# Will this change to a Trainium2 kernel pass its check?

The kernel runs 3 model parts in a row (eva02, sana, gemma270) on the 8 cores of one Trainium2 chip. It is written with Tile and Bass and kept as a source tree under src/, which a build step joins into one file. The check builds it, runs it in the instruction-level simulator with the race detector on, and compares the outputs with a reference. The source before the change passes.

## The change

~~~diff
--- a/src/common/exchange.py
+++ b/src/common/exchange.py
@@ -58,6 +58,23 @@
         self.sent[name] = (here, ENGINES, None)
         m.named.append(whole)
         return there
+    def probe(self, name, *after):
+        m, g = self.m, self.m.nc.gpsimd
+        if not hasattr(self, "pl"):
+            self.pl = m.tc.alloc_semaphore("probe_here")
+            self.pn = 0
+        sems = [m.tc.alloc_semaphore(f"probe_{name}_{r}") for r in range(1, 8)]
+        self.probes = getattr(self, "probes", []) + sems
+        m.pool.wait(*after)
+        for arm in g.switch_core_id(n=ARMS):
+            rank = arm.logical % CORES
+            if rank:
+                pid_, rid_, mask_ = route_to_first(arm.logical)
+                g.remote_sem_update(sems[rank - 1], self.pl, pid_, rid_, mask_ & -mask_)
+            else:
+                g.sem_inc(self.pl, 1)
+        self.pn += 1
+        self.sent["probe"] = (self.pl, self.pn, None)
     def await_at_first(self, there, whole):
         m, s = self.m, self.m.nc.sync
         total = (CORES - 1) * ENGINES
@@ -67,6 +84,8 @@
     def pass_after(self, mark, whole):
         m, s = self.m, self.m.nc.sync
         m.sp.wait(mark)
+        for sem in getattr(self, "probes", []):
+            s.wait_ge(sem, (m.pid == 0) * 1)
         s.keepalive_nop([s.lower_ap(whole)])
         m.also[m.sp.mark(s.nop())] = [whole]
     def settle(self, *arrivals):
--- a/src/eva02/attend.py
+++ b/src/eva02/attend.py
@@ -87,6 +87,7 @@
     L.early_free = [L.v_done, L.products_at["q", 1][1]]
     m.stream.done("e_qkv", L.v_done)
     L.mixT_at = []
+    m.exchange.probe("t0", L.mix_at[0])
     for tile in range(1, TILES):
         s = 2 * tile
         if tile + 1 < TILES:
@@ -103,6 +104,8 @@
             peaks.half(m, L, tile + 2, 1)
         if tile + 1 < TILES:
             scores(m, L, s + 2)
+        if tile == 4:
+            m.exchange.probe("t4", L.p_free[(s + 1) % 3] if 0 else L.mix_at[3])
         if tile == 6:
             turn_mix(m, L, (0, 1, 2, 3, 4, 5), 4, m.dve)
         values(m, L, s + 1)
--- a/src/gemma270/layer.py
+++ b/src/gemma270/layer.py
@@ -6,6 +6,7 @@
     qkv.project(m, L)
     qkv.rotate(m, L)
     next(tail)
+    m.exchange.probe("y1", *y1_at)
     last_y1()
     attend.all_scores(m, L, lambda: qkv.factors(m, L))
     m.preload("Exp")
@@ -16,6 +17,7 @@
     qkv.scale_v(m, L)
     attend.values(m, L)
 def rest(m, L):
+    m.exchange.probe("mix2", L.mix_at)
     project.project(m, L)
     ffn.norm(m, L)
     m.preload("Gelu_apprx_tanh")
--- a/src/sana/layer.py
+++ b/src/sana/layer.py
@@ -2,12 +2,14 @@
 from src.sana import config as C, ffn, mix, norm_in, project, qkv
 def to_state(m, L, cols, rows, y0_at, beside_norm, beside_state):
     qkv.begin(m, rows, ("k", 2), ("v", 0))
+    m.exchange.probe("y0", *[at for _, at in y0_at])
     back = beside_norm()
     norm_in.turned(m, L, cols, y0_at)
     back()
     m.dve.mark(m.nc.vector.memset(L.part, 0.0))
     qkv.keys(m, L, rows)
     qkv.values(m, L, rows)
+    m.exchange.probe("state", L.part_at)
     mix.total(m, L, mix.trade(m, L))
     qkv.queries(m, L, cols)
     beside_state()
--- a/src/sana/project.py
+++ b/src/sana/project.py
@@ -37,5 +37,6 @@
     m.dve.wait(cols.ready)
     pieces = [((0, 1, 2, 3), 4, m.act), ((4, 5, 6, 7, 8), 5, m.dve)]
     L.h2T_at = turn.normalized(m, L.m2, L.x1, L.x1_at, L.z, L.hT, pieces, lambda k: cols.col("sana_g_m", k), lambda k: cols.col("sana_b_m", k))
+    m.exchange.probe("h2", *L.h2T_at.values())
     L.peer_at = m.exchange.to_peer("s_hT", L.hT_peer, L.hT, list(L.h2T_at.values()))
 
--- a/src/schedule.py
+++ b/src/schedule.py
@@ -62,6 +62,8 @@
         load_cache(m, G, "k", E.early_free)
         load_cache(m, G, "v", [], [0])
         m.sp.wait(hello)
+        m.exchange.probe("v0", G.kv_at["v", 0])
+        m.exchange.probe("mixT", *E.mixT_at)
         project.trade(m, E, rows, lambda: turn_keys((0, 1), (3, 6), m.dve, m.act)())
         scols.turn(4)
         gcols.turn(5)
~~~

## Review

The diff adds probe, pass_after waits and a sent["probe"] entry in src/common/exchange.py. How do the unchanged methods around these hunks use self.sent, ENGINES and remote updates, and what does settle wait on?

~~~text
$ cat -n src/common/exchange.py | sed -n '1,80p'
1	from concourse.replica_groups import get_cc_xor_peer_info, get_hbm_peer
2	from src.common.arena import FP32, WIDTH
3	ARMS, CORES = 128, 8
4	ENGINES = 8
5	def route_to_first(logical):
6	    peer = get_cc_xor_peer_info(logical, logical % CORES)
7	    mask, kept = peer.peer_dma_mask, 0
8	    for bit in range(16):
9	        if mask >> bit & 1 and kept.bit_count() < ENGINES:
10	            kept |= 1 << bit
11	    assert kept.bit_count() == ENGINES
12	    return peer.peer_pid, peer.peer_routing_id, kept
13	class Exchange:
14	    PAIR_ENGINES = 16
15	    def __init__(self, m):
16	        self.m = m
17	        self.at = 0
18	        self.sent = {}
19	    def box(self, name, shape, dtype):
20	        n = WIDTH[dtype]
21	        for d in shape[1:]:
22	            n *= d
23	        t = self.m.sbuf.place(name, shape, dtype, "mail", self.at)
24	        self.at += -(-n // 32) * 32
25	        return t
26	    def semaphores(self, name):
27	        return self.m.tc.alloc_semaphore(f"{name}_there"), self.m.tc.alloc_semaphore(f"{name}_here")
28	    def spread(self, name, out, in_, after, **pattern):
29	        m = self.m
30	        there, here = self.semaphores(name)
31	        m.pool.wait(*after)
32	        m.nc.gpsimd.remote_dma_broadcast_einops(out, in_, remote_sem=there, local_sem=here, **pattern)
33	        self.sent[name] = (here, m.nc.gpsimd.remote_dma_broadcast_local_sem_inc, None)
34	        return (there, 16, None)
35	    def hello(self, after):
36	        out = self.box("hello", [128, 8, 2], FP32)
37	        return self.spread("hello", out, self.m.const["zero"][:, 0:2], [after], repeat="R p c -> S p R c")
38	    def to_peer(self, name, out, in_, after):
39	        m, g = self.m, self.m.nc.gpsimd
40	        there, here = self.semaphores(name)
41	        m.pool.wait(*after)
42	        for arm in g.switch_core_id(n=ARMS):
43	            peer = get_hbm_peer(arm.pa)
44	            assert peer.peer_dma_mask.bit_count() == self.PAIR_ENGINES
45	            g.remote_dma(out, in_, there, here, peer.peer_pid, peer.peer_routing_id, peer.peer_dma_mask)
46	        self.sent[name] = (here, self.PAIR_ENGINES, None)
47	        return (there, self.PAIR_ENGINES, None)
48	    def to_first(self, name, whole, in_, after):
49	        m, g = self.m, self.m.nc.gpsimd
50	        there, here = self.semaphores(name)
51	        m.pool.wait(*after)
52	        for arm in g.switch_core_id(n=ARMS):
53	            rank = arm.logical % CORES
54	            if rank:
55	                g.remote_dma(whole[rank * 128 : (rank + 1) * 128, :], in_, there, here, *route_to_first(arm.logical))
56	            else:
57	                g.sem_inc(here, ENGINES)
58	        self.sent[name] = (here, ENGINES, None)
59	        m.named.append(whole)
60	        return there
61	    def await_at_first(self, there, whole):
62	        m, s = self.m, self.m.nc.sync
63	        total = (CORES - 1) * ENGINES
64	        s.wait_ge(there, (m.pid == 0) * total)
65	        s.clobber_nop([s.lower_ap(whole)])
66	        m.also[m.sp.mark(s.nop())] = [whole]
67	    def pass_after(self, mark, whole):
68	        m, s = self.m, self.m.nc.sync
69	        m.sp.wait(mark)
70	        s.keepalive_nop([s.lower_ap(whole)])
71	        m.also[m.sp.mark(s.nop())] = [whole]
72	    def settle(self, *arrivals):
73	        self.m.pool.wait(*self.sent.values(), *arrivals)
~~~

settle at exchange.py:73 waits in pool on each entry of self.sent; to_first at 48-60 sends from nonzero ranks, and pass_after at 67-71 waits on SP. The diff's schedule.py hunk waits for hello on SP. In which order does src/schedule.py issue hello, the layers holding probes, pass_after and settle?

~~~text
$ cat -n src/schedule.py | sed -n '38,112p'
38	    rows = consts.Rows(m, shelf, 2496)
39	    strided = consts.Strided(m, shelf, "eva02_g_a", "eva02_b_a")
40	    def turn_keys(groups, banks, *lanes):
41	        back = [cache.turn_keys(m, G, n, bank) for n, bank in zip(groups, banks)]
42	        return lambda: [write(lane) for write, lane in zip(back, lanes)]
43	    with m.section("eva02_sana"):
44	        consts.load(m, m.act)
45	        tokens.load_all(m, E, lambda: strided.load(m.sp))
46	        consts.build(m)
47	        for x in (cols, scols, gcols):
48	            x.clear()
49	        cols.load(m.sp)
50	        eva02.begin(m, E)
51	        eva02.fill(m, E)
52	        rows.clear()
53	        eva02.projections(m, E, cols, strided)
54	        hello = m.exchange.hello(E.arm_at["k", 1])
55	        attend.run(m, E)
56	        m.preload("Sqrt")
57	        small = [lambda: rows.load(m.sp, ROWS), lambda: scols.load(m.sp), lambda: gcols.load(m.sp), lambda: tokens.load_own(m, E)]
58	        for load, upto in zip(small, ("e_gate0", "e_up0", "e_gate1", "e_up1")):
59	            m.stream.issue(upto=upto)
60	            load()
61	        m.stream.issue(upto="e_up2")
62	        load_cache(m, G, "k", E.early_free)
63	        load_cache(m, G, "v", [], [0])
64	        m.sp.wait(hello)
65	        project.trade(m, E, rows, lambda: turn_keys((0, 1), (3, 6), m.dve, m.act)())
66	        scols.turn(4)
67	        gcols.turn(5)
68	        m.sp.wait(m.exchange.sent["mix"])
69	        m.stream.issue(upto="e_down3")
70	        take = lambda i, view, out, mark: norm_in.take(m, S, i, view, out, mark)
71	        at_end = lambda: sana_qkv.begin(m, rows, ("k", 0), ("k", 1))
72	        eva02.rest(m, E, cols, rows, take, lambda: turn_keys([2], [7], m.act), at_end)
73	        load_cache(m, G, "v", [E.own_free], [1])
74	        def beside_norm():
75	            there.append(m.exchange.to_first("y0", y0_all, E.y, [at for _, at in E.y_at]))
76	            return turn_keys((3, 8), (7, 6), m.act, m.act)
77	        there = []
78	        sana.to_state(m, S, scols, rows, E.y_at, beside_norm, lambda: gemma_tables.build(m, G, gcols))
79	        sana.from_state(m, S, scols, rows, lambda: turn_keys((4, 5, 6, 7), (7, 1, 2, 3), m.dve, m.dve, m.dve, m.dve))
80	        m.stream.issue()
81	    with tc.manual_schedule(engines={mybir.EngineType.SP}):
82	        last_layer(m, E, S, G, outs, there, y0_all, y1_all, rows)
83	def last_layer(m, E, S, G, outs, there, y0_all, y1_all, rows):
84	    nc, wait = m.nc, m.exchange
85	    with m.section("y0_there"):
86	        wait.await_at_first(there[0], y0_all)
87	    store(nc, m.pid, outs[0], y0_all, E.y)
88	    with m.section("gemma270_scores"):
89	        tail = sana.finish(m, S, rows)
90	        gemma.to_scores(m, G, tail, S.y_at, lambda: there.append(wait.to_first("y1", y1_all, S.y, S.y_at)))
91	    with m.section("y1_there"):
92	        wait.await_at_first(there[1], y1_all)
93	    store(nc, m.pid, outs[1], y1_all, S.y, 0, 80)
94	    with m.section("gemma270_values"):
95	        gemma.from_scores(m, G)
96	    with m.section("gemma270_rest"):
97	        gemma.rest(m, G)
98	        wait.settle()
99	    with m.section("tokens_there"):
100	        wait.pass_after(G.all_at, y1_all)
101	    store(nc, m.pid, outs[1], y1_all, S.y, 80, 128)
102	    nc.sync.dma_start(out=outs[2].rearrange("n (k d) -> (n k) d", d=128), in_=G.rows[0 : 16 * 5, :])
~~~

src/schedule.py shows hello sent at line 54, its SP wait at 64, settle at 98 and pass_after at 100; the probes t0 and t4 sit in attend.run at 55, before line 64. Which files define remote_sem_update from the diff?

~~~text
$ grep -rnE 'remote_sem_update|def sem_inc|def alloc_semaphore' lib/concourse
(library or docs, not printed)
~~~

The grep showed remote_sem_update bound to a Rust method at bass.py:788 and alloc_semaphore declared at tile_rust.pyi:734; it did not show what the update does to its two semaphores, which stays open. The diff allocates seven semaphores per probe: when are they released or cleared?

~~~text
$ cat -n lib/concourse/tile_rust.pyi | sed -n '715,785p'
(library or docs, not printed)
~~~

tile_rust.pyi 734-751 puts the clear and release of such a semaphore at the close of the context, or earlier where free_semaphores is called inside a critical section; it gave no pool size, so the count stays open. The probe calls m.pool.wait, and settle waits on the tuple of pl and pn. How does the engine wrapper in src/common/machine.py turn such a tuple into a wait, and what does mark count?

~~~text
$ cat -n src/common/machine.py | sed -n '1,75p'
1	from contextlib import contextmanager
2	from concourse import mybir
3	from src.common import arena
4	class Lane:
5	    def __init__(self, tc, engine, name):
6	        self.e = engine
7	        self.sem = tc.alloc_semaphore(f"{name}_count")
8	        self.n, self.seen, self.section = 0, {}, None
9	    def enter(self, section):
10	        self.n, self.section = 0, section
11	        self.seen = {k: v for k, v in self.seen.items() if k[1] is None}
12	    def mark(self, inst):
13	        inst.then_inc(self.sem, 1)
14	        self.n += 1
15	        return (self.sem, self.n, self.section)
16	    @property
17	    def so_far(self):
18	        return (self.sem, self.n, self.section)
19	    def wait(self, *marks):
20	        for m in marks:
21	            if isinstance(m, list):
22	                self.wait(*m)
23	            elif m is not None and m[2] in (None, self.section):
24	                sem, value, section = m
25	                key = (id(sem), section)
26	                if self.seen.get(key, 0) < value:
27	                    self.e.wait_ge(sem, value)
28	                    self.seen[key] = value
29	class Batch:
30	    def __init__(self, tc, name):
31	        self.sem = tc.alloc_semaphore(name)
32	        self.n = 0
33	    def add(self, lane, out, in_):
34	        lane.e.dma_start(out=out, in_=in_).then_inc(self.sem, 16)
35	        self.n += 16
36	    @property
37	    def all(self):
38	        return (self.sem, self.n, None)
39	class Machine:
40	    def __init__(self, tc, ins):
41	        nc = tc.nc
42	        self.tc, self.nc, self.ins = tc, nc, ins
43	        self.pe = Lane(tc, nc.tensor, "pe")
44	        self.act = Lane(tc, nc.scalar, "act")
45	        self.dve = Lane(tc, nc.vector, "dve")
46	        self.pool = Lane(tc, nc.gpsimd, "pool")
47	        self.sp = Lane(tc, nc.sync, "sp")
48	        self.lanes = (self.pe, self.act, self.dve, self.pool, self.sp)
49	        self.sbuf = arena.Sbuf(nc)
50	        self.psum = arena.Psum(nc)
51	        self.const = {}
52	        self.stream = None
53	        self.exchange = None
54	    @contextmanager
55	    def section(self, name):
56	        done = {}
57	        for lane in self.lanes:
58	            lane.enter(name)
59	        self.psum.free = [None] * 8
60	        before = {i.name for i in self.nc.all_instructions()}
61	        with self.tc.tile_critical(name=name, done=done):
62	            self.also, self.named = {}, []
63	            yield self
64	            body = [i for i in self.nc.all_instructions() if i.name not in before]
65	            mine = [*self.sbuf.touched(body), self.psum.t[:], *self.named]
66	            for lane in self.lanes[:4]:
67	                if lane.n:
68	                    done[(lane.sem, lane.n)] = mine
69	            for (sem, value, _), tensors in self.also.items():
70	                done[(sem, value)] = tensors
71	    def preload(self, function):
72	        self.nc.scalar.preload_act_table(getattr(mybir.ActivationFunctionType, function))
73	    def bank_wait(self, bank):
74	        self.pe.wait(self.psum.free[bank])
75	    def bank_free(self, mark, *banks):
~~~

Lane.wait at machine.py:19-28 turns a tuple (sem, value, None) into one wait_ge, so settle waits for pl to reach pn. Open hazards: 64 more semaphores, overlapping data-less updates, many register waits on SP, and Pool order. What do the docs say on the number of semaphores, on remote semaphore updates and on outstanding ones?

~~~text
$ grep -rnE '[0-9]+ semaphores|semaphores? (pool|ids|left)|remote_sem|outstanding|in flight' docs
(library or docs, not printed)
~~~

The docs' lines gave no semaphore total; 02-tile.md line 171 names, among the cases that Tile does not cover, a GpSimd DMA that is still running when a REBASE comes, which resets the rings holding the descriptors of remote DMAs. The diff adds remote sends, all of them after that of hello (schedule.py:54). Which lines of bass.py speak of a REBASE, of the size of the ring or of how many semaphores exist?

~~~text
$ grep -rnE 'REBASE|ring_capacity|(NUM|MAX)_SEM|num_semaphores|total_semaphores|semaphores? (are|is) exhausted|out of semaphores' lib/concourse/bass.py
(nothing)
~~~

The Rust stubs may speak of these points, since bass.py line 788 binds remote_sem_update to a Rust method. Does the stub file bass_rust.pyi declare remote_sem_update, and does it speak of a REBASE or the semaphore pool?

~~~text
$ grep -rnE 'def remote_sem_update|REBASE|rebase|NUM_SEM|free_semaphore_count|semaphores left' lib/concourse/bass_rust.pyi
grep: lib/concourse/bass_rust.pyi: No such file or directory
~~~

The grep of bass.py printed no line, and the path given for the stub does not exist, so the REBASE, the size of the ring and the number of semaphores remain open. Which file of the library declares the Rust gpsimd method, and which lines speak of a semaphore total or of a REBASE?

~~~text
$ grep -rnE 'class RustBassGpSimd|    def remote_sem_update\(|NUM_SEMAPHORES|num_semaphores|(no|[0-9]+) free semaphores|semaphore_range|[0-9]{2,3} semaphores|class .*Remote.*Ring|outstanding remote|REBASE.*(ring|full|slots|every)' lib/concourse
(library or docs, not printed)
~~~

The library grep pointed to bass_core_rust.pyi lines 160-255 for RustBassGpSimd and remote_sem_update, and to tile.py line 656, where a REBASE resets rings that sends read; no pool total was printed. What arguments, increments and limits do the stub's remote_sem_update and its neighbours state?

~~~text
$ cat -n lib/concourse/bass_core_rust.pyi | sed -n '241,318p'
(library or docs, not printed)
~~~

The stub at lines 255-261 takes remote_sem, local_sem, pid, routing_id and mask in the probe's argument order; it states no increment size and no pool limit. The probes also wait on named marks. Where are mix_at, mixT_at, part_at, all_at and kv_at set, where are semaphores allocated, and where does Pool appear?

~~~text
$ grep -rnE 'alloc_semaphore|Batch\(|\bmix_at|mixT_at|part_at|kv_at\[|y1_at =|pool\.(wait|mark)|all_at|exchange\.' src
src/sana/mix.py:6:    return m.exchange.spread("shares", L.shares, L.part, [L.part_at], rearrange="R p (S c) -> S p R c")
src/sana/mix.py:11:    L.state_at = m.exchange.spread("state", L.state, L.total, [m.dve.mark(inst)], repeat="R p c -> S p (R c)")
src/sana/mix.py:12:    m.stream.hold("s_up2", m.exchange.sent["state"])
src/sana/mix.py:29:    L.mixT_at = []
src/sana/mix.py:35:        L.mixT_at += [turn.out_plain(m, m.act, L.mixT[:, a:b, :], src, bank, turned)] * (b - a)
src/sana/layer.py:19:    m.stream.hold("s_down2", m.exchange.sent["s_hT"])
src/sana/project.py:15:    done = dense.group(m, BANKS[c], C.CHUNK, lambda k: L.mixT[:, k, :], lambda k: w[:, k, :], ks, None, lambda k: L.mixT_at[k], first=False, last=last)
src/sana/project.py:40:    L.peer_at = m.exchange.to_peer("s_hT", L.hT_peer, L.hT, list(L.h2T_at.values()))
src/sana/plan.py:30:        self.hT_peer = m.exchange.box("s_hT_peer", [128, C.KT, 128], BF16)
src/sana/plan.py:31:        self.part_peer = m.exchange.box("s_part_peer", [128, C.D], BF16)
src/sana/plan.py:32:        self.shares = m.exchange.box("s_shares", [128, 8, C.SHARE], FP32)
src/sana/plan.py:33:        self.state = m.exchange.box("s_state", [128, 8 * C.SHARE], BF16)
src/sana/qkv.py:50:        L.part_at = m.dve.mark(m.nc.vector.tensor_copy(L.part[:, a:b], m.psum.bank(bank)[:, a:b]))
src/sana/qkv.py:51:        m.bank_free(L.part_at, bank)
src/schedule.py:54:        hello = m.exchange.hello(E.arm_at["k", 1])
src/schedule.py:68:        m.sp.wait(m.exchange.sent["mix"])
src/schedule.py:75:            there.append(m.exchange.to_first("y0", y0_all, E.y, [at for _, at in E.y_at]))
src/schedule.py:100:        wait.pass_after(G.all_at, y1_all)
src/common/stream.py:16:        self.sems = [m.tc.alloc_semaphore(f"slot{i}") for i in range(arena.SLOTS)]
src/common/machine.py:7:        self.sem = tc.alloc_semaphore(f"{name}_count")
src/common/machine.py:31:        self.sem = tc.alloc_semaphore(name)
src/common/consts.py:24:    batch = Batch(m.tc, "eye_load")
src/common/consts.py:31:        c["ones_at"] = m.pool.mark(nc.gpsimd.memset(c[name], value))
src/common/consts.py:44:        self.zeroed = self.m.pool.mark(self.m.nc.gpsimd.memset(self.t, 0.0))
src/common/consts.py:46:        batch = Batch(self.m.tc, "rows")
src/common/consts.py:69:        self.zeroed = self.m.pool.mark(self.m.nc.gpsimd.memset(self.raw, 0.0))
src/common/consts.py:71:        batch = Batch(self.m.tc, f"cols_{self.group}")
src/common/consts.py:100:        batch = Batch(self.m.tc, "strided")
src/common/exchange.py:27:        return self.m.tc.alloc_semaphore(f"{name}_there"), self.m.tc.alloc_semaphore(f"{name}_here")
src/common/exchange.py:31:        m.pool.wait(*after)
src/common/exchange.py:41:        m.pool.wait(*after)
src/common/exchange.py:51:        m.pool.wait(*after)
src/common/exchange.py:73:        self.m.pool.wait(*self.sent.values(), *arrivals)
src/common/pair.py:14:        at = self.m.exchange.to_peer(f"{self.name}{len(self.there)}", self.box[:, a:b], self.tile[:, a:b], marks)
src/gemma270/tables.py:5:    dve.wait(cols.ready, m.exchange.sent["mix"])
src/gemma270/project.py:8:    m.pe.wait(L.mix_at)
src/gemma270/project.py:26:    L.all_at = m.exchange.spread(
src/gemma270/plan.py:25:        self.all = m.exchange.box("g_all", [128, 8, C.KT, 2], FP32)
src/gemma270/plan.py:26:        self.parts = m.exchange.box("g_parts", [128, 8, C.KT * C.TOKENS], BF16)
src/gemma270/plan.py:44:        batch = Batch(m.tc, f"cache_{n}{b}")
(72 lines in all)
~~~

The src grep printed the list cut at 40 of 72 lines: part_at comes from DVE at qkv.py:50, the printed part holds allocation sites of semaphores, and the mix_at definition in attend.py was not shown. The heaviest open point is the 64 extra semaphores. What number of semaphore ids does a kernel own according to the docs?

~~~text
$ grep -rnE '[Ss]emaphores?\b.{0,70}\b(1[0-9]{2}|2[0-9]{2})\b|\b(1[0-9]{2}|2[0-9]{2})\b.{0,40}[Ss]emaphore|kernel_semaphore_range|poison set' docs
(library or docs, not printed)
~~~

The last grep gave 256 hardware semaphores per NeuronCore (SKILL.md line 55), but not how many ids a kernel owns, so that hazard stays open. The definitions of mix_at in attend.py and the increment size of remote_sem_update were not printed either.

## Verdict

1. The change adds nine data-less probes. Each allocates seven semaphores, one per nonzero rank, and increments a shared local semaphore pl; no tile bytes move.
2. Count of pl: rank 0 adds 1 per probe. A one-bit mask likely adds 1 elsewhere, as the eight-bit mask of route_to_first (exchange.py:5-12) goes with ENGINES at line 58; the size was not printed. settle (72-73, schedule.py:98) is issued after the nine probes in the diff and waits through Lane.wait (machine.py:19-28) for pn, the total, so no subset of increments meets it.
3. Remote counts: each semaphore belongs to one rank and one probe. Core 0 waits for 1, other cores for 0, in pass_after (schedule.py:100), as await_at_first does at exchange.py:64, so the increments are ordered before the close.
4. Pool order: probes wait on marks. part_at comes from DVE (sana/qkv.py:50) and spread waits on it too (sana/mix.py:6). For mix_at[0], mix_at[3] and y1_at the definitions were not read; a missing entry or a cycle stays open, likely absent.
5. Probes t0 and t4 precede the SP wait for hello (schedule.py:64), but follow the hello send (54).
6. The greatest risk is 64 more semaphores and 63 register waits on SP. The docs give 256 semaphores per core; the kernel's share was not found. Whether the semaphores fit stays open and is weighed as likely.

Forecast: passes.

## The check

~~~text
tile_stack_eva02_sana_gemma270.py: 43 modules, 2077 lines
Relative error of output 0 in the simulator: 4.547e-03
Relative error of output 1 in the simulator: 4.138e-03
Relative error of output 2 in the simulator: 5.546e-03
1 passed
~~~

## What the pass rests on

The check passed with the three outputs inside tolerance, so the open points of semaphore count and marks did not fire. The probe semaphores on core 0 are awaited by the loop in pass_after, before the context clears them. Which lines of the race detector's stub speak of a clear or an increment that no wait orders?

~~~text
$ grep -rnE 'SemaphoreRace|clear|unordered|increment' lib/concourse/race_detector.pyi
(library or docs, not printed)
~~~

race_detector.pyi declares SemaphoreRace at line 42 and describes a DMA increment not yet landed near 133-142; those lines did not show whether a clear is checked. The simulator's code may show whether a clear is checked. Which lines of bass_interp.py treat a semaphore clear or an increment still pending at the end of a run?

~~~text
$ grep -rnE 'SemaphoreRace|sem(aphore)?s?.{0,40}clear|clear.{0,40}sem(aphore)?s?|remote_sem.{0,60}(race|order|clear)' lib/concourse/bass_interp.py
(nothing)
~~~

The grep of bass_interp.py printed no line, so whether a clear is checked stays open. How does the race detector's stub, at lines 125-204, treat increments that have not landed and updates from other cores?

~~~text
$ cat -n lib/concourse/race_detector.pyi | sed -n '125,204p'
(library or docs, not printed)
~~~

The changed src/common/exchange.py now holds probe and the waits in pass_after. Which exact lines carry the loop over self.probes and the recorded count of pl?

~~~text
$ cat -n src/common/exchange.py | sed -n '60,92p'
60	        return there
61	    def probe(self, name, *after):
62	        m, g = self.m, self.m.nc.gpsimd
63	        if not hasattr(self, "pl"):
64	            self.pl = m.tc.alloc_semaphore("probe_here")
65	            self.pn = 0
66	        sems = [m.tc.alloc_semaphore(f"probe_{name}_{r}") for r in range(1, 8)]
67	        self.probes = getattr(self, "probes", []) + sems
68	        m.pool.wait(*after)
69	        for arm in g.switch_core_id(n=ARMS):
70	            rank = arm.logical % CORES
71	            if rank:
72	                pid_, rid_, mask_ = route_to_first(arm.logical)
73	                g.remote_sem_update(sems[rank - 1], self.pl, pid_, rid_, mask_ & -mask_)
74	            else:
75	                g.sem_inc(self.pl, 1)
76	        self.pn += 1
77	        self.sent["probe"] = (self.pl, self.pn, None)
78	    def await_at_first(self, there, whole):
79	        m, s = self.m, self.m.nc.sync
80	        total = (CORES - 1) * ENGINES
81	        s.wait_ge(there, (m.pid == 0) * total)
82	        s.clobber_nop([s.lower_ap(whole)])
83	        m.also[m.sp.mark(s.nop())] = [whole]
84	    def pass_after(self, mark, whole):
85	        m, s = self.m, self.m.nc.sync
86	        m.sp.wait(mark)
87	        for sem in getattr(self, "probes", []):
88	            s.wait_ge(sem, (m.pid == 0) * 1)
89	        s.keepalive_nop([s.lower_ap(whole)])
90	        m.also[m.sp.mark(s.nop())] = [whole]
91	    def settle(self, *arrivals):
92	        self.m.pool.wait(*self.sent.values(), *arrivals)
~~~

The stub at lines 169-188 declares update_semaphore and on_remote_dma_received, but did not show how a clear is judged; lines 87-88 of exchange.py hold the loop. This patch removes that loop alone. Does the race detector then report the remote increments on core 0 against the clear at the close of the context?

The loop at exchange.py lines 87-88 makes SP of core 0 wait until each probe semaphore has received its one increment from its rank. The context clears these semaphores at its close, unless free_semaphores inside a critical section does so earlier (tile_rust.pyi lines 735-737). Of the probes' semaphores, settle covers pl on the sender and not the arrival as core 0 knows it. Without the loop, no line that was read orders an increment from ranks 1 to 7 before that clear on core 0, so the check should fail with a semaphore race, likely between a remote update and the clear.

~~~diff
--- a/src/common/exchange.py
+++ b/src/common/exchange.py
@@ -84,8 +84,6 @@
     def pass_after(self, mark, whole):
         m, s = self.m, self.m.nc.sync
         m.sp.wait(mark)
-        for sem in getattr(self, "probes", []):
-            s.wait_ge(sem, (m.pid == 0) * 1)
         s.keepalive_nop([s.lower_ap(whole)])
         m.also[m.sp.mark(s.nop())] = [whole]
     def settle(self, *arrivals):
~~~

The build likely succeeds and the run should end with SemaphoreRace on core 0, naming a probe semaphore that another core increments and that is cleared at the end without an ordering wait.

~~~text
tile_stack_eva02_sana_gemma270.py: 43 modules, 2075 lines
E   concourse.bass_interp.WorkerRaceCondition: Worker process crashed during simulation: 1 (exit code 1)
E   Worker 1 raised bass_rust.SemaphoreRace: Pool (I-8740) clears semaphore 139:probe_t0_1 from 1 to 0 but is not ordered after these increments of it, which may then land after it:
E     core 1 (I-984) (incremented it to 1)
1 failed
~~~

## Why

In src/common/exchange.py, each call of probe gives each of ranks 1 to 7 a semaphore of its own to increment on core 0, and the loop in pass_after makes SP of core 0 wait until each has reached 1. With the loop the check passed. With that loop alone removed, worker 1, which is core 0, raised SemaphoreRace: Pool clears probe_t0_1 from 1 to 0 without being ordered after its increment by core 1. The wait of settle on pl stood in that run too and did not supply this order. The message names probe_t0_1; the runs do not isolate the other probe semaphores.

In these runs the clear of a semaphore that another core increments failed where the receiving core's wait for it was removed, and held where SP of core 0 waited for the count, as await_at_first does for to_first.

Read before the verdict: src/common/exchange.py:1-80, src/schedule.py:38-112, lib/concourse/tile_rust.pyi:715-785, src/common/machine.py:1-75, lib/concourse/bass_core_rust.pyi:241-318.
